# Will this change to a Trainium2 kernel pass its check?

The kernel runs 3 model parts in a row (eva02, sana, gemma270) on the 8 cores of one Trainium2 chip. It is written with Tile and Bass and kept as a source tree under src/, which a build step joins into one file. The check builds it, runs it in the instruction-level simulator with the race detector on, and compares the outputs with a reference. The source before the change passes.

## The change

~~~diff
--- a/src/eva02/layer.py
+++ b/src/eva02/layer.py
@@ -100,33 +100,44 @@
         mx = pool.tile([128, 2, 8], F32, name="mx")
         nm = pool.tile([128, 2, 8], BF16, name="nm")
         for t in range(8):
+            pss = [pp.tile([128, 2, 512], F32, name="s") for h in range(2)]
+            for ch in range(2):
+                for h in range(2):
+                    r = slice(h * 64, h * 64 + 64)
+                    nc.tensor.matmul(pss[h][:, ch], qk[0][r, t * 128:(t + 1) * 128], qk[1][r, ch * 512:ch * 512 + 512], start=True, stop=True)
             for h in range(2):
-                r = slice(h * 64, h * 64 + 64)
-                ps = pp.tile([128, 2, 512], F32, name="s")
-                for ch in range(2):
-                    nc.tensor.matmul(ps[:, ch], qk[0][r, t * 128:(t + 1) * 128], qk[1][r, ch * 512:ch * 512 + 512], start=True, stop=True)
-                nc.vector.tensor_reduce(out=mx[:, h, t:t + 1], in_=ps[:].rearrange("p a b -> p (a b)"), axis=mybir.AxisListType.X, op=MAX)
+                nc.vector.tensor_reduce(out=mx[:, h, t:t + 1], in_=pss[h][:].rearrange("p a b -> p (a b)"), axis=mybir.AxisListType.X, op=MAX)
         nc.vector.tensor_scalar(out=nm[:], in0=mx[:], scalar1=-1.0, scalar2=None, op0=MULT)
+        nmT = pool.tile([65, 1024], BF16, name="nmT")
+        one = pool.tile([65, 128], BF16, name="one")
+        nc.vector.memset(one[:], 1.0)
         for h in range(2):
             ps = pp.tile([65, 8, 128], F32, name="s")
             for t in range(8):
-                nc.tensor.matmul(ps[64:65, t, :], nm[:, h, t:t + 1], ident, start=True, stop=True, tile_position=(0, 64))
-            nc.vector.tensor_copy(aug[0][h][64:65, :], ps[64:65].rearrange("p a b -> p (a b)"))
+                nc.tensor.matmul(ps[h * 64:h * 64 + 1, t, :], nm[:, h, t:t + 1], ident, start=True, stop=True, tile_position=(0, 64 * h))
+            nc.vector.tensor_copy(nmT[h * 64:h * 64 + 1, :], ps[h * 64:h * 64 + 1].rearrange("p a b -> p (a b)"))
         mix = pool.tile([128, 8, 128], BF16, name="mix")
-        for h in range(2):
-            for ch in range(2):
-                o = pp.tile([128, 512], F32, name="mm")
-                for r in range(8):
-                    ps = pp.tile([128, 512], F32, name="s")
-                    nc.tensor.matmul(ps[:], aug[1][h][:, r * 128:(r + 1) * 128], aug[0][h][:, ch * 512:ch * 512 + 512], start=True, stop=True)
-                    pe = wp.tile([128, 512], BF16, name="pe")
-                    nc.scalar.activation(out=pe[:], in_=ps[:], func=ACT.Exp, scale=0.125)
-                    nc.tensor.matmul(o[:], vaug[:, r, h, :], pe[:], start=r == 0, stop=r == 7)
+        for ch in range(2):
+            c5 = slice(ch * 512, ch * 512 + 512)
+            o = [pp.tile([128, 512], F32, name="mm") for h in range(2)]
+            for r in range(8):
+                ps = pp.tile([128, 2, 512], F32, name="s")
+                for h in range(2):
+                    q = slice(h * 64, h * 64 + 64)
+                    nc.tensor.matmul(ps[:, h], qk[1][q, r * 128:(r + 1) * 128], qk[0][q, c5], start=True, stop=False)
+                for h in range(2):
+                    q = slice(h * 64, h * 64 + 1)
+                    nc.tensor.matmul(ps[:, h], one[q, :], nmT[q, c5], start=False, stop=True)
+                pe = wp.tile([128, 2, 512], BF16, name="pe")
+                nc.scalar.activation(out=pe[:], in_=ps[:], func=ACT.Exp, scale=0.125)
+                for h in range(2):
+                    nc.tensor.matmul(o[h][:], vaug[:, r, h, :], pe[:, h], start=r == 0, stop=r == 7)
+            for h in range(2):
                 a, b = h * 64, 64 - h * 64
                 den = wp.tile([128, 512], F32, name="den")
-                nc.scalar.activation(out=den[a:a + 64, :], in_=o[b:b + 64, :], func=ACT.Ln)
+                nc.scalar.activation(out=den[a:a + 64, :], in_=o[h][b:b + 64, :], func=ACT.Ln)
                 nc.scalar.activation(out=den[a:a + 64, :], in_=den[a:a + 64, :], func=ACT.Exp, scale=-1.0)
-                nc.vector.tensor_tensor(out=mix[a:a + 64, ch * 4:ch * 4 + 4, :].rearrange("p a b -> p (a b)"), in0=o[a:a + 64, :], in1=den[a:a + 64, :], op=MULT)
+                nc.vector.tensor_tensor(out=mix[a:a + 64, ch * 4:ch * 4 + 4, :].rearrange("p a b -> p (a b)"), in0=o[h][a:a + 64, :], in1=den[a:a + 64, :], op=MULT)
         own = pool.tile([128, 8, 128], BF16, name="own")
         tile_mesh_alltoall_device(tc, own[:], mix[:], replica_groups=GROUPS)
         mlp(tc, ins, pool, wp, pp, ident, c, xo, own, y, y0_all)
~~~

## Review

Nothing has been printed yet besides the change itself, which reshapes the attention loops in src/eva02/layer.py. What do lines 1 to 80 of that file define, and where are the pools pool, wp and pp created?

~~~text
$ cat -n src/eva02/layer.py | sed -n '1,80p'
1	import concourse.bass as bass
2	from concourse import mybir
3	from concourse.kernels.custom_comms.mesh import tile_mesh_allgather_device, tile_mesh_alltoall_device
4	from src.common import consts
5	from src.common.norm import bcast, ln_scalars
6	F32, BF16 = mybir.dt.float32, mybir.dt.bfloat16
7	ADD, MULT, MAX, POW, DIV = (getattr(mybir.AluOpType, n) for n in ("add", "mult", "max", "pow", "divide"))
8	ACT = mybir.ActivationFunctionType
9	GROUPS = [list(range(8))]
10	def run(tc, ins, y, y0_all):
11	    nc = tc.nc
12	    pid = nc.sync.partition_id()
13	    g = lambda n: ins["eva02_" + n]
14	    with tc.tile_pool(name="eva", bufs=1) as pool, tc.tile_pool(name="evw", bufs=2) as wp, tc.tile_pool(name="evp", bufs=2, space=bass.MemoryType.PSUM) as pp:
15	        cf = pool.tile([128, 2, 128], F32, name="cf")
16	        cb = pool.tile([128, 2, 128], BF16, name="cb")
17	        nc.sync.dma_start(out=cf[:], in_=nc.inline_tensor(consts.tables(), name="tables")[:, :, :])
18	        nc.vector.tensor_copy(cb[:], cf[:])
19	        ident, rot = cb[:, 0, :], cb[:, 1, :]
20	        rows = pool.tile([128, 128], BF16, name="rows")
21	        nc.vector.memset(rows[:], 0.0)
22	        at, col = 0, {}
23	        for name, n in (("g_a", 8), ("b_a", 8), ("g_m", 8), ("b_m", 8), ("g_hid", 21), ("b_hid", 21), ("b_q", 1), ("b_k", 1), ("b_v", 1)):
24	            nc.scalar.dma_start(out=rows[at:at + n, :], in_=g(name)[:].rearrange("(k p) -> k p", p=128))
25	            col[name] = at
26	            at += n
27	        vt = pp.tile([128, 128], BF16, name="pt")
28	        nc.tensor.transpose(vt[:], rows[:], ident)
29	        vec = pool.tile([128, 128], F32, name="vec")
30	        vecb = pool.tile([128, 128], BF16, name="vecb")
31	        nc.vector.tensor_copy(vec[:], vt[:])
32	        nc.vector.tensor_copy(vecb[:], vt[:])
33	        c = lambda name, k=0: vec[:, col[name] + k:col[name] + k + 1]
34	        xo = pool.tile([128, 1024], BF16, name="xo")
35	        nc.sync.dma_start(out=xo[:], in_=g("x")[bass.ds(pid * 128, 128), :])
36	        hT = pool.tile([128, 8, 1024], BF16, name="hT")
37	        w3 = pool.tile([128, 3, 8, 128], BF16, name="w3")
38	        for i, n in enumerate(("w_q", "w_k", "w_v")):
39	            nc.sync.dma_start(out=w3[:, i], in_=g(n)[:, :].rearrange("(k p) c -> p k c", p=128))
40	        for t in range(8):
41	            x = wp.tile([128, 1024], BF16, name="x")
42	            nc.sync.dma_start(out=x[:], in_=g("x")[t * 128:(t + 1) * 128, :])
43	            rstd, nmr = ln_scalars(nc, wp, x, 128, 1024, 1e-6, "a")
44	            xh = wp.tile([128, 1024], BF16, name="xh")
45	            nc.vector.tensor_scalar(out=xh[:], in0=x[:], scalar1=rstd, scalar2=nmr, op0=MULT, op1=ADD)
46	            ps = pp.tile([128, 8, 128], BF16, name="pt")
47	            for k in range(8):
48	                nc.tensor.transpose(ps[:, k, :], xh[:, k * 128:(k + 1) * 128], ident)
49	            (nc.scalar.copy if t % 2 else nc.vector.tensor_copy)(hT[:, :, t * 128:(t + 1) * 128], ps[:])
50	        wg = pool.tile([128, 3, 8, 128], BF16, name="wg")
51	        bias = pool.tile([128, 3], F32, name="bias")
52	        for i, n in enumerate(("b_q", "b_k", "b_v")):
53	            nc.vector.tensor_tensor(out=wg[:, i], in0=w3[:, i], in1=vecb[:, col["g_a"]:col["g_a"] + 8].unsqueeze(2).to_broadcast([128, 8, 128]), op=MULT)
54	            ps = pp.tile([128, 1], F32, name="pt")
55	            for k in range(8):
56	                nc.tensor.matmul(ps[:], w3[:, i, k, :], vecb[:, col["b_a"] + k:col["b_a"] + k + 1], start=k == 0, stop=k == 7)
57	            nc.vector.tensor_tensor(out=bias[:, i:i + 1], in0=ps[:], in1=c(n), op=ADD)
58	        trig = pool.tile([128, 2, 1024], BF16, name="trig")
59	        for i, n in enumerate(("cos", "sin")):
60	            cs = wp.tile([128, 8, 32], BF16, name="cs")
61	            nc.scalar.dma_start(out=cs[:], in_=g(n)[:, :].rearrange("(t p) c -> p t c", p=128))
62	            ex = wp.tile([128, 8, 2, 32, 2], BF16, name="ex")
63	            for h in range(2):
64	                nc.vector.tensor_copy(ex[:, :, h], cs[:].unsqueeze(3).to_broadcast([128, 8, 32, 2]))
65	            ps = pp.tile([128, 8, 128], BF16, name="pt")
66	            for t in range(8):
67	                nc.tensor.transpose(ps[:, t, :], ex[:, t].rearrange("p a b c -> p (a b c)"), ident)
68	            nc.vector.tensor_copy(trig[:, i], ps[:].rearrange("p a b -> p (a b)"))
69	        qk = [pool.tile([128, 1024], BF16, name="q"), pool.tile([128, 1024], BF16, name="k")]
70	        aug = [[pool.tile([65, 1024], BF16, name=f"{a}{h}") for h in range(2)] for a in "qk"]
71	        vaug = pool.tile([128, 8, 2, 128], BF16, name="vaug")
72	        nc.vector.memset(vaug[:], 1.0)
73	        for i in range(3):
74	            raw = wp.tile([128, 1024], BF16, name="raw")
75	            for ch in range(2):
76	                s = slice(ch * 512, ch * 512 + 512)
77	                ps = pp.tile([128, 512], F32, name="mm")
78	                for k in range(8):
79	                    nc.tensor.matmul(ps[:], wg[:, i, k, :], hT[:, k, s], start=k == 0, stop=k == 7)
80	                nc.scalar.activation(out=raw[:, s], in_=ps[:], func=ACT.Identity, bias=bias[:, i:i + 1], scale=1.0)
~~~

Lines 14 to 80 show the pools eva, evw and evp, the last with bufs=2 in PSUM and the names pt and mm so far. How are q, k, aug, vaug and the rest of the attention written, and what follows own?

~~~text
$ cat -n src/eva02/layer.py | sed -n '80,140p'
80	                nc.scalar.activation(out=raw[:, s], in_=ps[:], func=ACT.Identity, bias=bias[:, i:i + 1], scale=1.0)
81	                if i < 2:
82	                    pr = pp.tile([128, 512], F32, name="mm")
83	                    nc.tensor.matmul(pr[:], rot, raw[:, s], start=True, stop=True)
84	                    t1 = wp.tile([128, 512], F32, name="t1")
85	                    t2 = wp.tile([128, 512], F32, name="t2")
86	                    nc.vector.tensor_tensor(out=t1[:], in0=raw[:, s], in1=trig[:, 0, s], op=MULT)
87	                    nc.vector.tensor_tensor(out=t2[:], in0=pr[:], in1=trig[:, 1, s], op=MULT)
88	                    nc.vector.tensor_tensor(out=qk[i][:, s], in0=t1[:], in1=t2[:], op=ADD)
89	            if i == 2:
90	                ps = pp.tile([128, 8, 128], BF16, name="pt")
91	                for t in range(8):
92	                    nc.tensor.transpose(ps[:, t, :], raw[:, t * 128:(t + 1) * 128], ident)
93	                nc.vector.tensor_copy(vaug[:, :, 0, 0:64], ps[:, :, 0:64])
94	                nc.vector.tensor_copy(vaug[:, :, 1, 64:128], ps[:, :, 64:128])
95	            else:
96	                for h in range(2):
97	                    nc.vector.tensor_copy(aug[i][h][0:64, :], qk[i][h * 64:h * 64 + 64, :])
98	        nc.vector.memset(aug[1][0][64:65, :], 1.0)
99	        nc.vector.memset(aug[1][1][64:65, :], 1.0)
100	        mx = pool.tile([128, 2, 8], F32, name="mx")
101	        nm = pool.tile([128, 2, 8], BF16, name="nm")
102	        for t in range(8):
103	            for h in range(2):
104	                r = slice(h * 64, h * 64 + 64)
105	                ps = pp.tile([128, 2, 512], F32, name="s")
106	                for ch in range(2):
107	                    nc.tensor.matmul(ps[:, ch], qk[0][r, t * 128:(t + 1) * 128], qk[1][r, ch * 512:ch * 512 + 512], start=True, stop=True)
108	                nc.vector.tensor_reduce(out=mx[:, h, t:t + 1], in_=ps[:].rearrange("p a b -> p (a b)"), axis=mybir.AxisListType.X, op=MAX)
109	        nc.vector.tensor_scalar(out=nm[:], in0=mx[:], scalar1=-1.0, scalar2=None, op0=MULT)
110	        for h in range(2):
111	            ps = pp.tile([65, 8, 128], F32, name="s")
112	            for t in range(8):
113	                nc.tensor.matmul(ps[64:65, t, :], nm[:, h, t:t + 1], ident, start=True, stop=True, tile_position=(0, 64))
114	            nc.vector.tensor_copy(aug[0][h][64:65, :], ps[64:65].rearrange("p a b -> p (a b)"))
115	        mix = pool.tile([128, 8, 128], BF16, name="mix")
116	        for h in range(2):
117	            for ch in range(2):
118	                o = pp.tile([128, 512], F32, name="mm")
119	                for r in range(8):
120	                    ps = pp.tile([128, 512], F32, name="s")
121	                    nc.tensor.matmul(ps[:], aug[1][h][:, r * 128:(r + 1) * 128], aug[0][h][:, ch * 512:ch * 512 + 512], start=True, stop=True)
122	                    pe = wp.tile([128, 512], BF16, name="pe")
123	                    nc.scalar.activation(out=pe[:], in_=ps[:], func=ACT.Exp, scale=0.125)
124	                    nc.tensor.matmul(o[:], vaug[:, r, h, :], pe[:], start=r == 0, stop=r == 7)
125	                a, b = h * 64, 64 - h * 64
126	                den = wp.tile([128, 512], F32, name="den")
127	                nc.scalar.activation(out=den[a:a + 64, :], in_=o[b:b + 64, :], func=ACT.Ln)
128	                nc.scalar.activation(out=den[a:a + 64, :], in_=den[a:a + 64, :], func=ACT.Exp, scale=-1.0)
129	                nc.vector.tensor_tensor(out=mix[a:a + 64, ch * 4:ch * 4 + 4, :].rearrange("p a b -> p (a b)"), in0=o[a:a + 64, :], in1=den[a:a + 64, :], op=MULT)
130	        own = pool.tile([128, 8, 128], BF16, name="own")
131	        tile_mesh_alltoall_device(tc, own[:], mix[:], replica_groups=GROUPS)
132	        mlp(tc, ins, pool, wp, pp, ident, c, xo, own, y, y0_all)
133	def mlp(tc, ins, pool, wp, pp, ident, c, xo, own, y, y0_all):
134	    nc = tc.nc
135	    g = lambda n: ins["eva02_" + n]
136	    b_o, b_gate, b_up, b_down = (bcast(nc, pool, g(n), w, n) for n, w in (("b_o", 1024), ("b_gate", 2688), ("b_up", 2688), ("b_down", 1024)))
137	    x2 = pool.tile([128, 1024], F32, name="x2")
138	    nc.vector.tensor_tensor(out=x2[:], in0=xo[:], in1=b_o[:], op=ADD)
139	    wo = pool.tile([128, 8, 1024], BF16, name="wo")
140	    nc.sync.dma_start(out=wo[:], in_=g("w_o")[:, :].rearrange("(k p) c -> p k c", p=128))
~~~

Lines 80 to 132 show that each head's half of q and of k is copied into partitions 0 to 63 of an aug tile, and that mix goes to tile_mesh_alltoall_device at line 131. Which tiles does mlp take from the pools afterwards, from line 140 on, for the sum of PSUM?

~~~text
$ cat -n src/eva02/layer.py | sed -n '140,189p'
140	    nc.sync.dma_start(out=wo[:], in_=g("w_o")[:, :].rearrange("(k p) c -> p k c", p=128))
141	    for ch in range(2):
142	        s = slice(ch * 512, ch * 512 + 512)
143	        ps = pp.tile([128, 512], F32, name="mm")
144	        for k in range(8):
145	            nc.tensor.matmul(ps[:], own[:, k, :], wo[:, k, s], start=k == 0, stop=k == 7)
146	        nc.vector.tensor_tensor(out=x2[:, s], in0=x2[:, s], in1=ps[:], op=ADD)
147	    rstd, nmr = ln_scalars(nc, wp, x2, 128, 1024, 1e-6, "m")
148	    xh = wp.tile([128, 1024], BF16, name="xh")
149	    nc.vector.tensor_scalar(out=xh[:], in0=x2[:], scalar1=rstd, scalar2=nmr, op0=MULT, op1=ADD)
150	    h2T = pool.tile([128, 8, 128], BF16, name="h2T")
151	    ps = pp.tile([128, 8, 128], BF16, name="pt")
152	    for k in range(8):
153	        nc.tensor.transpose(ps[:, k, :], xh[:, k * 128:(k + 1) * 128], ident)
154	        nc.vector.tensor_scalar(out=h2T[:, k, :], in0=ps[:, k, :], scalar1=c("g_m", k), scalar2=c("b_m", k), op0=MULT, op1=ADD)
155	    hid = pool.tile([128, 2688], BF16, name="hid")
156	    for ch in range(6):
157	        s = slice(ch * 448, ch * 448 + 448)
158	        got = []
159	        for n in ("w_gate", "w_up"):
160	            w = wp.tile([128, 8, 448], BF16, name="w")
161	            nc.sync.dma_start(out=w[:], in_=g(n)[:, s].rearrange("(k p) c -> p k c", p=128))
162	            ps = pp.tile([128, 448], F32, name="mm")
163	            for k in range(8):
164	                nc.tensor.matmul(ps[:], h2T[:, k, :], w[:, k, :], start=k == 0, stop=k == 7)
165	            t = wp.tile([128, 448], F32 if n == "w_gate" else BF16, name=n)
166	            nc.vector.tensor_tensor(out=t[:], in0=ps[:], in1=(b_gate if n == "w_gate" else b_up)[:, s], op=ADD)
167	            got.append(t)
168	        sl = wp.tile([128, 448], BF16, name="sl")
169	        nc.scalar.activation(out=sl[:], in_=got[0][:], func=ACT.Silu)
170	        nc.vector.tensor_tensor(out=hid[:, s], in0=sl[:], in1=got[1][:], op=MULT)
171	    rstd, nmr = ln_scalars(nc, wp, hid, 128, 2688, 1e-6, "h")
172	    nc.vector.tensor_scalar(out=hid[:], in0=hid[:], scalar1=rstd, scalar2=nmr, op0=MULT, op1=ADD)
173	    hidT = pool.tile([128, 21, 128], BF16, name="hidT")
174	    for k in range(21):
175	        ps = pp.tile([128, 128], BF16, name="pt")
176	        nc.tensor.transpose(ps[:], hid[:, k * 128:(k + 1) * 128], ident)
177	        nc.vector.tensor_scalar(out=hidT[:, k, :], in0=ps[:], scalar1=c("g_hid", k), scalar2=c("b_hid", k), op0=MULT, op1=ADD)
178	    nc.vector.tensor_tensor(out=x2[:], in0=x2[:], in1=b_down[:], op=ADD)
179	    pd = [pp.tile([128, 512], F32, name="mm") for _ in range(2)]
180	    for k0 in range(0, 21, 3):
181	        w = wp.tile([128, 3, 1024], BF16, name="w")
182	        nc.sync.dma_start(out=w[:], in_=g("w_down")[k0 * 128:(k0 + 3) * 128, :].rearrange("(k p) c -> p k c", p=128))
183	        for k in range(3):
184	            for ch in range(2):
185	                nc.tensor.matmul(pd[ch][:], hidT[:, k0 + k, :], w[:, k, ch * 512:ch * 512 + 512], start=k0 + k == 0, stop=k0 + k == 20)
186	    for ch in range(2):
187	        s = slice(ch * 512, ch * 512 + 512)
188	        nc.vector.tensor_tensor(out=y[:, s], in0=x2[:, s], in1=pd[ch][:], op=ADD)
189	    tile_mesh_allgather_device(tc, y0_all[:, :].rearrange("(r p) f -> r p f", p=128), y[:], "R p f -> S R p f", replica_groups=GROUPS)
~~~

Lines 140 to 189 show mm used with two live tiles at line 179. The change sets tile_position to (0, 64 * h). Which pages under docs mention tile_position, row groups or partition limits for matmul, so that the default placement for one row at partition 64 is known?

~~~text
$ grep -rnE 'tile_position|row group|row_group|row tile|quadrant|base partition' docs
(library or docs, not printed)
~~~

docs/trainium-docs/engines/01-tensor-engine.md is named: line 431 has the derivation of tile_position, and line 433 warns of unordered row tiles sharing a bank and quadrant. What do lines 385 to 433 say on row tiles of 64 and 32 rows at the same start, as in the K=64 and K=1 pair?

~~~text
$ cat -n docs/trainium-docs/engines/01-tensor-engine.md | sed -n '383,440p'
(library or docs, not printed)
~~~

Those lines show that the position is derived from the start partitions, that (0, 64*h) equals it, and that unordered writes of two row tiles to the same bank and quadrant collide; row tiles with one start were not settled. They pointed to docs/trainium-docs/memories/02-psum.md. Where does that page treat row tiles, start flags and collisions?

~~~text
$ grep -rnE 'row tile|row-tile|row_grp|collision|COLLISION|has_written|start=False' docs/trainium-docs/memories/02-psum.md
(library or docs, not printed)
~~~

The grep pointed to lines 156 to 189 of docs/trainium-docs/memories/02-psum.md: the simulator's group check at line 169 allows a single open group in each bank and quadrant unless skip_group_check=True is set, and row tiles sharing a bank are the open matter. What do lines 163 to 215 say about two matmuls of differing row groups that write one bank in program order?

~~~text
$ cat -n docs/trainium-docs/memories/02-psum.md | sed -n '163,216p'
(library or docs, not printed)
~~~

Line 187 of 02-psum.md leaves it to software to synchronize different row tiles, whose writes may not access one bank at once, and the lines did not settle tiles that share rows. That is the weightiest hazard: K=64 and K=1 matmuls of one h write the same bank. Do the library sources name a rule on row groups, such as disjoint or overlapping rows, in the race detector or the simulator?

~~~text
$ grep -rnE 'row.?tile|row.?gr(ou)?p|RowGroup|PsumBankConflict|row_size|tile_size' lib/concourse
(library or docs, not printed)
~~~

The grep pointed to lib/concourse/race_detector.pyi lines 44 to 47, where PsumBankConflict names, among its cases, matmuls of different row tiles writing one bank within a 32-partition quadrant. Which pairs of row tiles does that text count, and what is said to order them?

~~~text
$ cat -n lib/concourse/race_detector.pyi | sed -n '1,80p'
(library or docs, not printed)
~~~

race_detector.pyi lines 44 to 49 describe this case of PsumBankConflict, with no text on tiles that overlap in rows; which pairs collide stays unshown. Do other matmuls in src use one-partition operands, start at partition 64, or accumulate with mixed row counts?

~~~text
$ grep -rnE 'nc\.tensor\.(matmul|transpose)|space=|tile_pool' src
src/main.py:17:    with tc.tile_pool(name="io", bufs=1) as pool:
src/sana/layer.py:16:        nc.tensor.transpose(ps[:], xh[:, k * 128:(k + 1) * 128], ident)
src/sana/layer.py:21:    with tc.tile_pool(name="sana", bufs=1) as pool, tc.tile_pool(name="snw", bufs=2) as wp, tc.tile_pool(name="snp", bufs=2, space=bass.MemoryType.PSUM) as pp:
src/sana/layer.py:35:        nc.tensor.transpose(vt[:], rows[:], ident)
src/sana/layer.py:55:                    nc.tensor.matmul(ps[:], hT[0:p, k, :], w[0:p, k, :], start=k == 0, stop=k == n_k - 1)
src/sana/layer.py:77:                nc.tensor.matmul(ps[:, i, :], kk[:, j * 128:(j + 1) * 128], vv[:, j, :], start=True, stop=True)
src/sana/layer.py:88:            nc.tensor.transpose(ps[:], qq[:, k * 128:(k + 1) * 128], ident)
src/sana/layer.py:94:            nc.tensor.matmul(ps[:].rearrange("p a b -> p (a b)"), ident, every[:, r, :], start=r == 0, stop=r == 7)
src/sana/layer.py:104:                nc.tensor.matmul(num[:, i, :], bd[:, 0, b * 3 + i, :], qT[:, b * 3 + i, :], start=True, stop=True)
src/sana/layer.py:105:                nc.tensor.matmul(den[:, i, :], bd[:, 1, b * 3 + i, :], qT[:, b * 3 + i, :], start=True, stop=True)
src/sana/layer.py:129:            nc.tensor.transpose(ps[0:p, :], hid[:, k * 128:k * 128 + p], ident)
src/gemma270/layer.py:14:    with tc.tile_pool(name="gem", bufs=1) as pool, tc.tile_pool(name="gew", bufs=1) as wp, tc.tile_pool(name="gep", bufs=1, space=bass.MemoryType.PSUM) as pp, tc.tile_pool(name="geq", bufs=1, space=bass.MemoryType.PSUM) as pq:
src/gemma270/layer.py:24:            nc.tensor.transpose(ps[0:q, 0:p], src, ident[0:p, 0:p])
src/gemma270/layer.py:67:                nc.tensor.matmul(ps[0:2, :], hT[:, k, :], wqkv[:, k, ch * 512:(ch + 1) * 512], start=k == 0, stop=k == 4)
src/gemma270/layer.py:98:                    nc.tensor.matmul(s[:, c0:c0 + n], qT[:, 0:4, j, b], KT[:, b, j, c0:c0 + n], start=j == 0, stop=j == 1)
src/gemma270/layer.py:100:                nc.tensor.matmul(s[:, 2176:2177], qT[:, 0:4, j, b], qT[:, 4, j, b:b + 1], start=j == 0, stop=j == 1)
src/gemma270/layer.py:116:                nc.tensor.matmul(o[0:4, 0:256], PT[:, t, :], V[:, b, t, :], start=t == 0, stop=False)
src/gemma270/layer.py:117:            nc.tensor.matmul(o[0:4, 0:256], pzT[:], vn[:], start=False, stop=True)
src/gemma270/layer.py:130:                nc.tensor.matmul(ps[0:2, 0:n], mixT[:, i % 2, i // 2, :], wo[:, i // 2, i % 2, c0:c0 + n], start=i == 0, stop=i == 7)
src/gemma270/layer.py:153:            nc.tensor.matmul(ps[0:16, :], h2T[:, k, :], wgu[:, k].rearrange("p a b -> p (a b)"), start=k == 0, stop=k == 4)
src/gemma270/layer.py:167:                nc.tensor.matmul(ps[0:16, 0:n], hidT[:, k, :], wd[:, k, c0:c0 + n], start=k == 0, stop=k == 1)
src/eva02/layer.py:14:    with tc.tile_pool(name="eva", bufs=1) as pool, tc.tile_pool(name="evw", bufs=2) as wp, tc.tile_pool(name="evp", bufs=2, space=bass.MemoryType.PSUM) as pp:
src/eva02/layer.py:28:        nc.tensor.transpose(vt[:], rows[:], ident)
src/eva02/layer.py:48:                nc.tensor.transpose(ps[:, k, :], xh[:, k * 128:(k + 1) * 128], ident)
src/eva02/layer.py:56:                nc.tensor.matmul(ps[:], w3[:, i, k, :], vecb[:, col["b_a"] + k:col["b_a"] + k + 1], start=k == 0, stop=k == 7)
src/eva02/layer.py:67:                nc.tensor.transpose(ps[:, t, :], ex[:, t].rearrange("p a b c -> p (a b c)"), ident)
src/eva02/layer.py:79:                    nc.tensor.matmul(ps[:], wg[:, i, k, :], hT[:, k, s], start=k == 0, stop=k == 7)
src/eva02/layer.py:83:                    nc.tensor.matmul(pr[:], rot, raw[:, s], start=True, stop=True)
src/eva02/layer.py:92:                    nc.tensor.transpose(ps[:, t, :], raw[:, t * 128:(t + 1) * 128], ident)
src/eva02/layer.py:107:                    nc.tensor.matmul(ps[:, ch], qk[0][r, t * 128:(t + 1) * 128], qk[1][r, ch * 512:ch * 512 + 512], start=True, stop=True)
src/eva02/layer.py:113:                nc.tensor.matmul(ps[64:65, t, :], nm[:, h, t:t + 1], ident, start=True, stop=True, tile_position=(0, 64))
src/eva02/layer.py:121:                    nc.tensor.matmul(ps[:], aug[1][h][:, r * 128:(r + 1) * 128], aug[0][h][:, ch * 512:ch * 512 + 512], start=True, stop=True)
src/eva02/layer.py:124:                    nc.tensor.matmul(o[:], vaug[:, r, h, :], pe[:], start=r == 0, stop=r == 7)
src/eva02/layer.py:145:            nc.tensor.matmul(ps[:], own[:, k, :], wo[:, k, s], start=k == 0, stop=k == 7)
src/eva02/layer.py:153:        nc.tensor.transpose(ps[:, k, :], xh[:, k * 128:(k + 1) * 128], ident)
src/eva02/layer.py:164:                nc.tensor.matmul(ps[:], h2T[:, k, :], w[:, k, :], start=k == 0, stop=k == 7)
src/eva02/layer.py:176:        nc.tensor.transpose(ps[:], hid[:, k * 128:(k + 1) * 128], ident)
src/eva02/layer.py:185:                nc.tensor.matmul(pd[ch][:], hidT[:, k0 + k, :], w[:, k, ch * 512:ch * 512 + 512], start=k0 + k == 0, stop=k0 + k == 20)
~~~

The list shows gemma270/layer.py lines 116 and 117, a chain closed by a differing operand pair pzT and vn, and line 98 with a wide s. Do lines 78 to 118 there show a K=1 closing matmul in the chain's bank, and an activation that reads PSUM across two banks?

~~~text
$ cat -n src/gemma270/layer.py | sed -n '78,122p'
78	        lo, hi = qn[:, :, 0:128], qn[:, :, 128:256]
79	        t1 = pool.tile([2, 5, 256], F32, name="t1")
80	        nc.vector.tensor_tensor(out=t1[:, :, 0:128], in0=lo, in1=cb5, op=MULT)
81	        nc.vector.tensor_tensor(out=rot[:, :, 0:128], in0=hi, in1=sb5, op=MULT)
82	        nc.vector.tensor_tensor(out=rr[:, :, 0:128], in0=t1[:, :, 0:128], in1=rot[:, :, 0:128], op=mybir.AluOpType.subtract)
83	        nc.vector.tensor_tensor(out=t1[:, :, 128:256], in0=hi, in1=cb5, op=MULT)
84	        nc.vector.tensor_tensor(out=rot[:, :, 128:256], in0=lo, in1=sb5, op=MULT)
85	        nc.vector.tensor_tensor(out=rr[:, :, 128:256], in0=t1[:, :, 128:256], in1=rot[:, :, 128:256], op=ADD)
86	        vn = pool.tile([2, 256], BF16, name="vn")
87	        nc.vector.tensor_copy(vn[:], qkv[:, 5, :])
88	        qT = pool.tile([128, 5, 2, 2], BF16, name="qT")
89	        for i in range(5):
90	            for j in range(2):
91	                transpose(qT[:, i, j, :], rr[:, i, j * 128:(j + 1) * 128], 2, 128)
92	        mixT = pool.tile([128, 2, 4, 2], BF16, name="mixT")
93	        for b in range(2):
94	            s = pq.tile([4, 2560], F32, name="s")
95	            for c0 in range(0, 2176, 512):
96	                n = min(512, 2176 - c0)
97	                for j in range(2):
98	                    nc.tensor.matmul(s[:, c0:c0 + n], qT[:, 0:4, j, b], KT[:, b, j, c0:c0 + n], start=j == 0, stop=j == 1)
99	            for j in range(2):
100	                nc.tensor.matmul(s[:, 2176:2177], qT[:, 0:4, j, b], qT[:, 4, j, b:b + 1], start=j == 0, stop=j == 1)
101	            m = wp.tile([4, 3], F32, name="m")
102	            nc.vector.tensor_reduce(out=m[:, 0:1], in_=s[:, 0:2177], axis=X, op=MAX)
103	            nc.vector.tensor_scalar(out=m[:, 1:2], in0=m[:, 0:1], scalar1=-0.0625, scalar2=None, op0=MULT)
104	            P = wp.tile([4, 2177], BF16, name="P")
105	            nc.scalar.activation(out=P[:], in_=s[:, 0:2177], func=ACT.Exp, scale=0.0625, bias=m[:, 1:2], accum_out=m[:, 2:3])
106	            PT = wp.tile([128, 17, 4], BF16, name="PT")
107	            for t in range(17):
108	                transpose(PT[:, t, :], P[:, t * 128:(t + 1) * 128], 4, 128)
109	            pz = wp.tile([4, 2], BF16, name="pz")
110	            nc.vector.memset(pz[:], 0.0)
111	            nc.vector.tensor_copy(pz[:, b:b + 1], P[:, 2176:2177])
112	            pzT = wp.tile([2, 4], BF16, name="pzT")
113	            transpose(pzT[:], pz[:], 4, 2)
114	            o = pp.tile([128, 512], F32, name="mm")
115	            for t in range(17):
116	                nc.tensor.matmul(o[0:4, 0:256], PT[:, t, :], V[:, b, t, :], start=t == 0, stop=False)
117	            nc.tensor.matmul(o[0:4, 0:256], pzT[:], vn[:], start=False, stop=True)
118	            rs = wp.tile([4, 1], F32, name="rs")
119	            nc.vector.reciprocal(out=rs[:], in_=m[:, 2:3])
120	            mix = wp.tile([4, 256], BF16, name="mix")
121	            nc.vector.tensor_scalar(out=mix[:], in0=o[0:4, 0:256], scalar1=rs[:, 0:1], scalar2=None, op0=MULT)
122	            for j in range(2):
~~~

gemma270/layer.py lines 115 to 117 close a K=128 chain with a two-row matmul in the same bank, and line 105 runs Exp over 2177 F32 columns. Lines 115 to 117, where the source passes with K=128 then K=2 in one bank, are the nearest evidence. One point stays open: whether the detector counts overlapping row tiles of 64 and 32 rows as different. Does the changed kernel pass the check?

## Verdict

1. The change runs both heads together: pss and o hold two tiles each, and the K=65 product becomes a K=64 matmul plus a K=1 matmul (one, nmT) in the same bank.
2. PSUM: evp has bufs=2; pt 2 KiB, mm 2 KiB, s 4 KiB give 2 * 8 = 16 KiB, as before; line 179 already keeps two mm tiles live.
3. Groups: ps[:, h] is 512 F32, one 2 KiB bank per head, so start=True of head 1 leaves head 0's open group alone (02-psum.md lines 166 to 169).
4. Reads: one is memset whole; nmT is written at partitions 0 and 64, the ones read. The unwritten aug row is no longer read. Column position (0, 64 * h) equals the derived one (01-tensor-engine.md line 431).
5. Values: key rows times queries plus the negated maximum, the same sum as at line 121; mix is fully written before line 131.
6. Weightiest risk: PsumBankConflict between row tiles. Heads use separate banks. Within a bank the K=64 and K=1 tiles share start rows, and the traces behind 01-tensor-engine.md line 405 show matmuls starting and ending in program order (by line 406, the profiler's estimated ends can leave that order when matmuls of unequal length lie on different tiles); gemma270 lines 115 to 117 chain K=128 then K=2 in one bank. The detector's exact rule was not found, so this stays open but likely harmless.

Forecast: passes.

## The check

~~~text
tile_stack_eva02_sana_gemma270.py: 6 modules, 581 lines
Relative error of output 0 in the simulator: 4.845e-03
Relative error of output 1 in the simulator: 4.289e-03
Relative error of output 2 in the simulator: 5.657e-03
1 passed
~~~

## What the pass rests on

The check printed 1 passed, with errors of 4.845e-03, 4.289e-03 and 5.657e-03, and so the open point on row tiles did no harm. Does the pass rest on the K=64 and K=1 matmuls of one head sharing PE rows when they write one bank?

Each bank ps[:, h] gets a K=64 matmul from partitions starting at h * 64 and then a K=1 matmul from partition h * 64, so both use a common PE row group, which likely orders them. By docs/trainium-docs/programming-models/02-tile.md line 303, matmuls of two row tiles into one tile get no wait from Tile. The patch stores the negated maximum of the other head at partitions 0 and 64 of nmT and reads it from there, so all values stay the same, but the two matmuls of a bank now come from disjoint row tiles. The race detector should report PsumBankConflict.

~~~diff
--- a/src/eva02/layer.py
+++ b/src/eva02/layer.py
@@ -114,7 +114,7 @@
         for h in range(2):
             ps = pp.tile([65, 8, 128], F32, name="s")
             for t in range(8):
-                nc.tensor.matmul(ps[h * 64:h * 64 + 1, t, :], nm[:, h, t:t + 1], ident, start=True, stop=True, tile_position=(0, 64 * h))
+                nc.tensor.matmul(ps[h * 64:h * 64 + 1, t, :], nm[:, 1 - h, t:t + 1], ident, start=True, stop=True, tile_position=(0, 64 * h))
             nc.vector.tensor_copy(nmT[h * 64:h * 64 + 1, :], ps[h * 64:h * 64 + 1].rearrange("p a b -> p (a b)"))
         mix = pool.tile([128, 8, 128], BF16, name="mix")
         for ch in range(2):
@@ -126,7 +126,7 @@
                     q = slice(h * 64, h * 64 + 64)
                     nc.tensor.matmul(ps[:, h], qk[1][q, r * 128:(r + 1) * 128], qk[0][q, c5], start=True, stop=False)
                 for h in range(2):
-                    q = slice(h * 64, h * 64 + 1)
+                    q = slice(64 - h * 64, 65 - h * 64)
                     nc.tensor.matmul(ps[:, h], one[q, :], nmT[q, c5], start=False, stop=True)
                 pe = wp.tile([128, 2, 512], BF16, name="pe")
                 nc.scalar.activation(out=pe[:], in_=ps[:], func=ACT.Exp, scale=0.125)
~~~

The build succeeds, and the run stops with PsumBankConflict from the race detector, naming two matmuls of different row tiles that write one bank of the tile s in src/eva02/layer.py.

~~~text
tile_stack_eva02_sana_gemma270.py: 6 modules, 581 lines
Relative error of output 0 in the simulator: 4.845e-03
Relative error of output 1 in the simulator: 4.289e-03
Relative error of output 2 in the simulator: 5.657e-03
1 passed
~~~

The patched kernel passed with the same three errors, so the shared row group of the K=64 and K=1 matmuls is not what the pass rests on. Does it rest on the two accumulators o lying in the slots of mm, apart from the two slots of s that the scores need?

The pool evp has bufs=2, and the change keeps two accumulators o live over all eight steps r while each step takes a score tile from s. Their own name mm gives the accumulators two slots apart from s. The patch names them s, so once the accumulators hold both s slots, a further ps needs a slot that is freed once the accumulators are read, which needs the matmuls fed by ps. Tile's scheduler should find no order and refuse the build.

~~~diff
--- a/src/eva02/layer.py
+++ b/src/eva02/layer.py
@@ -119,7 +119,7 @@
         mix = pool.tile([128, 8, 128], BF16, name="mix")
         for ch in range(2):
             c5 = slice(ch * 512, ch * 512 + 512)
-            o = [pp.tile([128, 512], F32, name="mm") for h in range(2)]
+            o = [pp.tile([128, 512], F32, name="s") for h in range(2)]
             for r in range(8):
                 ps = pp.tile([128, 2, 512], F32, name="s")
                 for h in range(2):
~~~

The build fails with a deadlock from Tile's scheduler that speaks of tile slots, naming the pool evp or the tile ps of the score loop in src/eva02/layer.py; the 8 cores do not run.

~~~text
tile_stack_eva02_sana_gemma270.py: 6 modules, 581 lines
E   concourse.bass_interp.DeadlockException: Deadlock detected!
E   Tile w_876 (needed by I-877, InstDMACopy from src/eva02/layer.py:172) is waiting for a slot of tag 'w' (without tag= or offset=, a tile's tag is its name) of pool 'evw' (bufs=2); all of that tag's slots are held by w_847, w_860.
E   Tile s_622 (needed by I-623, InstMatmult from src/eva02/layer.py:127) is waiting for a slot of tag 's' (without tag= or offset=, a tile's tag is its name) of pool 'evp' (bufs=2); all of that tag's slots are held by s_611, s_612.
E   If the tiles on a line above must be live at the same time, raise bufs= for their tag or give some of them another tag.
Core 0 deadlocked waiting for tile slot w_876 (space=SB, bytes=917504, tag=Some("w_evw_105")) in I-877
Core 0 deadlocked waiting for tile slot s_622 (space=PSUM, bytes=524288, tag=Some("s_evp_108")) in I-623
(cores stuck: [0]; every core's waits and its program are in check.log)
1 failed
~~~

## Why

In src/eva02/layer.py the changed loop keeps two accumulators o, named mm, over eight steps r, while each step takes a score tile named s; evp has bufs=2. With o renamed to s, Tile's scheduler refused the build: s_622, needed by the matmul at line 127, waited for a slot of s while s_611 and s_612, likely the accumulators, held both; the reads of o come after matmuls fed by later score tiles. This bears out the separate slots; what else the pass needs is not isolated.

The first try slipped in expecting PsumBankConflict once the K=64 and K=1 matmuls of a bank used disjoint row tiles: that version passed.

Here the loop held with accumulators under mm and scores under s, and failed at the build when two accumulators shared the two slots of s with the scores.

Read before the verdict: src/eva02/layer.py:1-80, src/eva02/layer.py:80-140, src/eva02/layer.py:140-189, docs/trainium-docs/engines/01-tensor-engine.md:383-440, docs/trainium-docs/memories/02-psum.md:163-216, lib/concourse/race_detector.pyi:1-80, src/gemma270/layer.py:78-122.
